# Will this change to a Trainium2 kernel pass its check?

The kernel runs 3 model parts in a row (bertl, mixerl, mpt1b) on the 8 cores of one Trainium2 chip. It is written with Tile and Bass and kept as a source tree under src/, which a build step joins into one file. The check builds it, runs it in the instruction-level simulator with the race detector on, and compares the outputs with a reference. The source before the change passes.

## The change

~~~diff
--- a/src/bertl/residual.py
+++ b/src/bertl/residual.py
@@ -1,6 +1,6 @@
 from src.bertl.config import GROUPS, ROWS
 from src.common import norms
-from src.common.ctx import ALU
+from src.common.ctx import ALU, BF
 from src.common.section import Section
 def own(k):
     a, s, add = k.a, k.s, k.nc.vector.tensor_tensor
@@ -8,13 +8,19 @@
         m = s.dve.mark(add(out=a[out][:], in0=a[x][:], in1=a[y][: a[x].shape[0]], op=ALU.add))
         s.ends(m, a[out], a[x], a[y])
         yield
+def halves(k, g):
+    both = k.a[ROWS[g][1]][: GROUPS[g][1]].bitcast(BF)
+    return both[:, :1024], both[:, 1024:]
 def keep(k, g):
-    a = k.a
+    a, v = k.a, k.nc.vector
     rows = GROUPS[g][1]
     sn, tn, i, _ = ROWS[g]
     mean, r = a[f"ln{i}"][:rows, 12:13], a[f"ln{i}"][:rows, 16:17]
     x, t = a[sn][:rows], a[tn][:rows]
+    high, low = halves(k, g)
     with Section(k, "keep" + g) as s:
-        m = norms.affine(k, s.dve, x, t, x, mean, r, a["r_ga"][:rows], a["r_bab"][:rows])
+        s.dve.wait(norms.affine(k, s.dve, x, t, x, mean, r, a["r_ga"][:rows], a["r_bab"][:rows]))
+        s.dve.wait(s.dve.mark(v.tensor_copy(out=high, in_=x)))
+        m = s.dve.mark(v.tensor_tensor(out=low, in0=x, in1=high, op=ALU.subtract))
         s.ends(m, a[sn], a[tn], a[f"ln{i}"], a["r_ga"], a["r_bab"])
 
--- a/src/bertl/secondnorm.py
+++ b/src/bertl/secondnorm.py
@@ -1,7 +1,16 @@
 from src.bertl.config import EPS, GROUPS, ROWS, SUMS
+from src.bertl.residual import halves
 from src.common import norms
 from src.common.ctx import ALU
 from src.common.section import Section
+def add_kept(k, g):
+    nc, a = k.nc, k.a
+    rows = GROUPS[g][1]
+    with Section(k, "add_kept" + g) as s:
+        for n in range(2):
+            for i, part in enumerate(halves(k, g)):
+                mm = nc.tensor.matmul(a.pairs[SUMS][:rows, n, :], lhsT=a["ident"][:rows, :rows], rhs=part[:, n * 512 : (n + 1) * 512], start=i == 0, stop=False)
+        s.ends(s.pe.mark(mm), a.pairs[SUMS], a["ident"], a[ROWS[g][1]])
 def add_up(k, g, js):
     nc, a = k.nc, k.a
     tiles, rows = GROUPS[g]
@@ -10,22 +19,23 @@
             bank = a.pairs[SUMS][:rows, n, :]
             for j in js:
                 rhs = a[f"rp{j}"][:, n * 512 : (n + 1) * 512]
-                mm = nc.tensor.matmul(bank, lhsT=a["sel" + g][:, j - tiles[0], :], rhs=rhs, start=j == tiles[0], stop=j == tiles[-1])
+                mm = nc.tensor.matmul(bank, lhsT=a["sel" + g][:, j - tiles[0], :], rhs=rhs, start=False, stop=j == tiles[-1])
         m = s.pe.mark(mm)
         s.ends(m, a.pairs[SUMS], a["sel" + g], *(a[f"rp{j}"] for j in js))
 def second_norm(k, g):
-    nc, a = k.nc, k.a
+    a = k.a
     rows = GROUPS[g][1]
-    sn, tn, i, _ = ROWS[g]
-    ln, y0 = a[f"ln{2 + i}"], a["y0" + g]
+    sn, _, i, _ = ROWS[g]
+    x, t, ln, y0 = a.pairs[SUMS][:rows], a[sn][:rows], a[f"ln{2 + i}"], a["y0" + g]
     with Section(k, "second_norm" + g) as s:
-        marks = []
-        for n in range(2):
-            x = a[sn][:rows, n * 512 : (n + 1) * 512]
-            m = s.dve.mark(nc.vector.tensor_tensor(out=x, in0=a.pairs[SUMS][:rows, n, :], in1=x, op=ALU.add))
-            marks.append(norms.half_stats(k, ln, n, x, m))
+        marks = [norms.half_stats(k, ln, n, x[:, n, :]) for n in range(2)]
+        mean, r, m, p = norms.moments(k, ln, rows, EPS, *marks)
+        t2 = t.rearrange("p (n c) -> p n c", n=2)
+        gain = a["r_gm"][:rows].rearrange("p (n c) -> p n c", n=2)
+        s.dve.wait(m)
+        m = s.dve.mark(k.nc.vector.scalar_tensor_tensor(out=t2, in0=x, scalar=mean, in1=gain, op0=ALU.subtract, op1=ALU.mult))
         s.ends(m, a.pairs[SUMS])
-        mean, r, m, p = norms.moments(k, ln, rows, EPS, *marks)
-        m = norms.affine(k, s.dve, y0[:], a[tn][:rows], a[sn][:rows], mean, r, a["r_gm"][:rows], a["r_bm"][:rows], m, p)
-        s.ends(m, ln, a[tn], a[sn], y0, a["r_gm"], a["r_bm"])
+        s.dve.wait(m, p)
+        m = s.dve.mark(k.nc.vector.scalar_tensor_tensor(out=y0[:], in0=t, scalar=r, in1=a["r_bm"][:rows], op0=ALU.mult, op1=ALU.add))
+        s.ends(m, ln, a[sn], y0, a["r_gm"], a["r_bm"])
 
--- a/src/mixerl/channelnorm.py
+++ b/src/mixerl/channelnorm.py
@@ -5,18 +5,24 @@
 from src.mixerl.config import COL, EPS
 def norm(k):
     nc, a = k.nc, k.a
-    ln = a["ln5"]
+    ln, pair = a["ln5"], a.pairs[3]
     with Section(k, "channel_norm") as s:
-        marks = []
-        for n in range(2):
-            c = slice(n * 512, (n + 1) * 512)
-            m = s.dve.mark(nc.vector.tensor_tensor(out=a["x1m"][:, c], in0=a["ot"][:, c], in1=a["y0A"][:, c], op=ALU.add))
-            marks.append(norms.half_stats(k, ln, n, a["x1m"][:, c], m))
+        c, full = [slice(n * 512, (n + 1) * 512) for n in range(2)], []
+        for x, last in (("y0A", False), ("ot", True)):
+            for n in range(2):
+                full.append(s.pe.mark(nc.tensor.matmul(pair[:96, n, :], lhsT=a["ident"][:96, :96], rhs=a[x][:, c[n]], start=not last, stop=last)))
+        def keep(n, *after):
+            s.act.wait(*after)
+            return s.act.mark(nc.scalar.copy(out=a["x1m"][:, c[n]], in_=pair[:96, n, :]))
+        marks = [norms.half_stats(k, ln, 0, pair[:96, 0, :], full[2])]
+        marks.append(norms.half_stats(k, ln, 1, pair[:96, 1, :], keep(1, full[3])))
+        kept = keep(0, marks[0])
         mean, r, _, m = norms.moments(k, ln, 96, EPS, *marks)
         for n in range(2):
-            c = slice(n * 512, (n + 1) * 512)
-            m = norms.center(k, s.dve, a["n1"][:, c], a["x1m"][:, c], mean, r, m)
-        s.ends(m, a["x1m"], a["ot"], a["y0A"], ln, a["n1"])
+            m = norms.center(k, s.dve, a["n1"][:, c[n]], pair[:96, n, :], mean, r, m, kept)
+        s.ends(full[3], a["ot"], a["y0A"], a["ident"])
+        s.ends(kept, a["x1m"], pair)
+        s.ends(m, ln, a["n1"], pair)
 def flip(k):
     a = k.a
     parts = [(slice(0, 64), lambda f: a["n1T0"][:, f, :]), (slice(64, 96), lambda f: a["n1T1"][:, f, :])]
--- a/src/schedule.py
+++ b/src/schedule.py
@@ -72,7 +72,7 @@
 def second_link(k):
     a = k.a
     outs = [a[n][:] for n in ("allxB", *(f"rp{j}" for j in range(6)), "ht", "ot")]
-    with Link(k, "tokens", 10, [*outs, k.every[0][0:768, :]]) as link:
+    with Link(k, "tokens", 9, outs) as link:
         mpt1b_loads.up(k)
         for j in range(6):
             for m in range(2 * j, 2 * j + 2) if j < 2 else ():
@@ -87,6 +87,7 @@
             send_part(k, link, f"rp{j}", f"part{j}")
         for m in range(2):
             up(k, "wu", "allxB", "hidB", m, "bertl")
+        secondnorm.add_kept(k, "A")
         for tiles in ([0, 1, 2, 3], [4], [5]):
             secondnorm.add_up(k, "A", tiles)
         secondnorm.second_norm(k, "A")
@@ -97,19 +98,18 @@
         warm(k, 4, 0)
         for j in (6, 7):
             down(k, "wd", "hidB", j - 6, f"part{j}")
-        warm(k, 7, 0)
+        warm(k, 12, 0)
         tokenmix.up(k)
         tokenmix.down(k)
         link.scatter(a["ot"][:], a["o2"][:], "R (S q) j c -> S (j q) (R c)", hold=True, S=8, q=16)
-        for j in (8, 9):
-            down(k, "wd", "hidB", j - 6, f"part{j}")
-        warm(k, 10, 0)
-        channelnorm.norm(k)
-        rows_out(k, link, 0, 0, 6, a["y0A"][:])
 def third_link(k):
     a = k.a
     outs = ("alln0", "alln1", *(f"mrp{j}" for j in range(6)), *(f"rp{j}" for j in range(6, 10)), "palln")
-    with Link(k, "channels", 13, [a[n][:] for n in outs]) as link:
+    with Link(k, "channels", 14, [*(a[n][:] for n in outs), k.every[0][0:768, :]]) as link:
+        for j in (8, 9):
+            down(k, "wd", "hidB", j - 6, f"part{j}")
+        rows_out(k, link, 0, 0, 6, a["y0A"][:])
+        channelnorm.norm(k)
         channelnorm.flip(k)
         for c in range(2):
             link.gather(a[f"alln{c}"][:], a[f"n1T{c}"][:], "R p k t -> S p R k t", hold=True)
@@ -137,6 +137,7 @@
             unit(j, 1)
         for m in range(1, 4):
             unit((1, m), 1)
+        secondnorm.add_kept(k, "B")
         secondnorm.add_up(k, "B", [6, 7, 8, 9])
         finish.finish(k, 0, lambda made: norm.norm(k, made))
         unit(4, 0)
~~~

## Review

The change moves sums onto the PSUM tile pairs[3], named by SUMS, and rewrites the calls to half_stats, center and affine. Where in src are these names defined and used, and which sections touch the PSUM pairs?

~~~text
$ grep -rnE 'SUMS|pairs|def (half_stats|moments|center|affine)' src
src/mpt1b/norm.py:16:            bank = a.pairs[2][:, half, :256]
src/mpt1b/norm.py:27:            s.ends(e, a.pairs[2])
src/mpt1b/finish.py:10:                c, bank = slice(512 * n, 512 * n + 512), a.pairs[2][:16, n, :]
src/mpt1b/finish.py:16:        s.ends(e, a["odd"], a.pairs[2])
src/mpt1b/finish.py:27:        s.ends(e, a[f"y2_{i}"], a["odd"], a.pairs[2 + i % 4 // 2])
src/bertl/secondnorm.py:1:from src.bertl.config import EPS, GROUPS, ROWS, SUMS
src/bertl/secondnorm.py:10:            bank = a.pairs[SUMS][:rows, n, :]
src/bertl/secondnorm.py:15:        s.ends(m, a.pairs[SUMS], a["sel" + g], *(a[f"rp{j}"] for j in js))
src/bertl/secondnorm.py:25:            m = s.dve.mark(nc.vector.tensor_tensor(out=x, in0=a.pairs[SUMS][:rows, n, :], in1=x, op=ALU.add))
src/bertl/secondnorm.py:27:        s.ends(m, a.pairs[SUMS])
src/bertl/config.py:8:SUMS = 3
src/bertl/probs.py:20:            mm = nc.tensor.matmul(a.pairs[i][:, h, cols], lhsT=a[f"k{h}"][:, 128 * key : 128 * key + 128], rhs=a[f"q{h}"][:, queries], start=True, stop=True)
src/bertl/probs.py:22:    e = s.act.mark(nc.scalar.activation(out=a[f"p{slot}"][:, :, :w], in_=a.pairs[i][:, :, :w], func=ACT.Exp, scale=0.125))
src/bertl/outproj.py:12:        bank = a.pairs[pair][:rows, n, :]
src/bertl/outproj.py:26:        m = s.dve.mark(nc.vector.tensor_tensor(out=a[sn][:rows, c], in0=a.pairs[pair][:rows, n, :], in1=a["xb" + g][:, c], op=ALU.add))
src/bertl/outproj.py:43:        s.ends(m, a.pairs[pair], a["cols0"])
src/bertl/outproj.py:49:        s.ends(k.free[2], a["q0"], a["q1"], a.pairs[1])
src/bertl/outproj.py:52:        s.ends(m, a["nrmA"], a.pairs[ROWS["A"][3]])
src/bertl/outproj.py:57:        s.ends(m, a["nrmB"], a.pairs[ROWS["B"][3]])
src/bertl/attention.py:67:                s.ends(mark, a.pairs[bank // 2])
src/common/flip.py:4:    banks, full = [a.pairs[pair][:, half, : 4 * rows] for half in range(2)], []
src/common/warm.py:6:        out = a.pairs[pair][:, 0, :].rearrange("p (a b) -> p a b", a=4)
src/common/warm.py:9:        s.ends(s.pe.mark(mm), a["ones"], a.pairs[pair])
src/common/arena.py:30:        self.pairs = [nc.alloc_psum_tensor(f"pair{i}", [128, 2, 512], F32) for i in range(4)]
src/common/arena.py:37:        return self.pairs[i // 2][:, i % 2, :]
src/common/mlp.py:12:        bank = a.pairs[i][:, 0, :n]
src/common/mlp.py:21:        s.ends(e, a.pairs[i], hid, *([cols] if cols is not None else []))
src/common/mlp.py:28:            bank = a.pairs[i][:, n, :]
src/common/mlp.py:34:            s.ends(s.act.mark(nc.scalar.copy(out=out, in_=bank)), a.pairs[i], part)
src/common/consts.py:44:        s.ends(m, a[vecs], a[cols], a["ident"], a.pairs[bank // 2])
src/common/norms.py:2:def half_stats(k, ln, h, src, *after):
src/common/norms.py:6:def moments(k, ln, rows, eps, *after):
src/common/norms.py:16:def center(k, line, out, src, mean, r, *after):
src/common/norms.py:19:def affine(k, line, out, t, src, mean, r, gain, bias, m=None, p=None):
src/mixerl/tokenmix.py:15:        s.ends(e, a["h1"], a["cols1"], a.pairs[2], a.pairs[3])
src/mixerl/tokenmix.py:33:        s.ends(e, a["cols1"], a.pairs[2])
src/mixerl/channelnorm.py:28:                s.ends(m, a.pairs[3], a["cols1"])
src/mixerl/finish.py:10:            bank, rhs = a.pairs[pair][rows, n, :], a[f"mrp{j}"][:, n * 512 : (n + 1) * 512]
src/mixerl/finish.py:23:            m = s.dve.mark(nc.vector.tensor_tensor(out=a["y1"][rows, c], in0=a.pairs[pair][rows, n, :], in1=a["x1m"][rows, c], op=ALU.add))
src/mixerl/finish.py:25:        s.ends(m, a["x1m"], a.pairs[pair])
~~~

The grep showed the pairs are allocated at src/common/arena.py:30 and the four statistics helpers are defined at src/common/norms.py:2, 6, 16 and 19. Do the helpers wait on the marks that the new calls pass or omit, and which engine does each use?

~~~text
$ cat -n src/common/norms.py | sed -n '1,50p'
1	from src.common.ctx import ALU
2	def half_stats(k, ln, h, src, *after):
3	    s = k.s
4	    s.dve.wait(*after)
5	    return s.dve.mark(k.nc.vector.bn_stats(out=ln[: src.shape[0], 6 * h : 6 * h + 6], in_=src))
6	def moments(k, ln, rows, eps, *after):
7	    s = k.s
8	    mean, var, v, r = (ln[:rows, i : i + 1] for i in (12, 13, 14, 16))
9	    s.dve.wait(*after)
10	    m = s.dve.mark(k.nc.vector.bn_aggr(out=ln[:rows, 12:14], in_=ln[:rows, 0:12].rearrange("p (c s) -> p c s", s=6)))
11	    s.pool.wait(m)
12	    s.pool.wait(s.pool.mark(k.nc.gpsimd.tensor_scalar(out=v, in0=var, scalar1=eps, scalar2=None, op0=ALU.add)))
13	    p = s.pool.mark(k.nc.gpsimd.tensor_tensor(out=r, in0=v, in1=k.a["power"][:rows], op=ALU.pow))
14	    s.ends(p, k.a["power"])
15	    return mean, r, m, p
16	def center(k, line, out, src, mean, r, *after):
17	    line.wait(*after)
18	    return line.mark(line.eng.tensor_scalar(out=out, in0=src, scalar1=mean, scalar2=r, op0=ALU.subtract, op1=ALU.mult))
19	def affine(k, line, out, t, src, mean, r, gain, bias, m=None, p=None):
20	    line.wait(m)
21	    m = line.mark(line.eng.scalar_tensor_tensor(out=t, in0=src, scalar=mean, in1=gain, op0=ALU.subtract, op1=ALU.mult))
22	    line.wait(m, p)
23	    return line.mark(line.eng.scalar_tensor_tensor(out=out, in0=t, scalar=r, in1=bias, op0=ALU.mult, op1=ALU.add))
~~~

The first grep placed the PSUM allocation at src/common/arena.py:30 and bank selection at line 37. What are the dtype and the tile placement?

~~~text
$ cat -n src/common/arena.py | sed -n '1,70p'
1	from src.common.ctx import BF, F32, I32
2	BASE = 16512
3	SIZE = 212800
4	BYTES = {BF: 2, F32: 4, I32: 4}
5	def plan_of(layers):
6	    plan = {}
7	    for rows in layers:
8	        for name, row in rows.items():
9	            assert name not in plan, name
10	            plan[name] = row
11	    return plan
12	def check(plan):
13	    spans = []
14	    for name, (off, shape, dt, first, last) in plan.items():
15	        size = BYTES[dt]
16	        for n in shape[1:]:
17	            size *= n
18	        assert off % 32 == 0 and off + size <= SIZE, (name, off, size)
19	        spans.append((off, off + size, first, last, name))
20	    spans.sort()
21	    for i, (lo, hi, first, last, name) in enumerate(spans):
22	        for lo2, hi2, first2, last2, name2 in spans[i + 1 :]:
23	            if lo2 >= hi:
24	                break
25	            assert last < first2 or last2 < first, f"{name} [{lo}, {hi}) and {name2} [{lo2}, {hi2}) share bytes in one phase"
26	class Arena:
27	    def __init__(self, nc, plan):
28	        check(plan)
29	        self.nc, self.plan, self.placed = nc, plan, {}
30	        self.pairs = [nc.alloc_psum_tensor(f"pair{i}", [128, 2, 512], F32) for i in range(4)]
31	    def __getitem__(self, name):
32	        if name not in self.placed:
33	            off, shape, dt, _, _ = self.plan[name]
34	            self.placed[name] = self.nc.alloc_sbuf_tensor_at(name, list(shape), dt, offset=BASE + off)
35	        return self.placed[name]
36	    def bank(self, i):
37	        return self.pairs[i // 2][:, i % 2, :]
~~~

norms.py:4, 9, 17 and 20 wait on what the caller passes, line 12 waits on a mark made in moments itself, line 22 waits on the caller's p and on affine's own new mark, and half_stats with no mark adds no wait of its own. arena.py:12-25 asserts that the planned byte lifetimes are disjoint, and lines 30-37 hold eight F32 banks. Hazards opened: a[tn] and a[sn] outliving their planned phase, a second writer in pair 3, dropped waits, link counts, and operand types. In what order do the schedule's lines place the users of pair 3 and the links?

~~~text
$ cat -n src/schedule.py | sed -n '38,117p'
38	        mixerl_loads.weights(k)
39	        k.pid = tc.nc.sync.partition_id()
40	        first_link(k)
41	        second_link(k)
42	        third_link(k)
43	        fourth_link(k)
44	def up(k, w, x, hid, m, layer):
45	    k.stream.drip()
46	    cols, col = ("cols0", bertl.COL["b_up"]) if layer == "bertl" else ("cols1", mixerl.COL["b_c0up"])
47	    mlp.up(k, k.a[w], k.a[x], k.a[hid], m, k.a[cols], col)
48	def down(k, w, hid, j, part):
49	    k.stream.drip()
50	    mlp.down(k, k.a[w], k.a[hid], j, k.a[part])
51	def send_part(k, link, dst, src):
52	    link.scatter(k.a[dst][:], k.a[src][:], "R (S q) n -> S (R q) n", S=8)
53	def first_link(k):
54	    a = k.a
55	    with Link(k, "attention", 4, [a[n][:] for n in ("recvA", "recvB", "allxA0", "allxA1")]) as link:
56	        group_a(k)
57	        link.scatter(a["recvA"][:], a["mixA"][:], "R p S t -> S p R t")
58	        warm(k, 8, 3)
59	        outproj.project_a(k)
60	        group_b(k, lambda k: outproj.flip(k, "A"))
61	        first = link.gather(a["allxA0"][:], a["x1TA"][:, 0], "R p k t -> S p R k t", hold=None)
62	        link.scatter(a["recvB"][:], a["mixB"][:], "R p S t -> S p R t")
63	        k.nc.scalar.preload_act_table_set("gelu_apprx_tanh_and_others")
64	        residual.keep(k, "A")
65	        warm(k, 12, 0)
66	        link.landed(first)
67	        link.gather(a["allxA1"][:], a["x1TA"][:, 1], "R p k t -> S p R k t", hold=True)
68	        for m in range(3):
69	            up(k, "wu", "allxA0", "hidA0", m, "bertl")
70	        outproj.project_b(k)
71	        up(k, "wu", "allxA0", "hidA0", 3, "bertl")
72	def second_link(k):
73	    a = k.a
74	    outs = [a[n][:] for n in ("allxB", *(f"rp{j}" for j in range(6)), "ht", "ot")]
75	    with Link(k, "tokens", 10, [*outs, k.every[0][0:768, :]]) as link:
76	        mpt1b_loads.up(k)
77	        for j in range(6):
78	            for m in range(2 * j, 2 * j + 2) if j < 2 else ():
79	                up(k, "wu", "allxA1", "hidA1", m, "bertl")
80	            if j == 0:
81	                outproj.flip_b(k)
82	                link.gather(a["allxB"][:], a["x1TB"][:], "R p k t -> S p R k t")
83	                consts.columns(k, "vecs1", "cols1", 6)
84	                consts.selectors(k)
85	                residual.keep(k, "B")
86	            down(k, "wd", f"hidA{j // 3}", j % 3, f"part{j}")
87	            send_part(k, link, f"rp{j}", f"part{j}")
88	        for m in range(2):
89	            up(k, "wu", "allxB", "hidB", m, "bertl")
90	        for tiles in ([0, 1, 2, 3], [4], [5]):
91	            secondnorm.add_up(k, "A", tiles)
92	        secondnorm.second_norm(k, "A")
93	        tokennorm.norm(k)
94	        link.scatter(a["ht"][:], a["h"][:], "R (j q) (S c) -> S (R q) j c", S=8, q=16)
95	        for m in range(2, 4):
96	            up(k, "wu", "allxB", "hidB", m, "bertl")
97	        warm(k, 4, 0)
98	        for j in (6, 7):
99	            down(k, "wd", "hidB", j - 6, f"part{j}")
100	        warm(k, 7, 0)
101	        tokenmix.up(k)
102	        tokenmix.down(k)
103	        link.scatter(a["ot"][:], a["o2"][:], "R (S q) j c -> S (j q) (R c)", hold=True, S=8, q=16)
104	        for j in (8, 9):
105	            down(k, "wd", "hidB", j - 6, f"part{j}")
106	        warm(k, 10, 0)
107	        channelnorm.norm(k)
108	        rows_out(k, link, 0, 0, 6, a["y0A"][:])
109	def third_link(k):
110	    a = k.a
111	    outs = ("alln0", "alln1", *(f"mrp{j}" for j in range(6)), *(f"rp{j}" for j in range(6, 10)), "palln")
112	    with Link(k, "channels", 13, [a[n][:] for n in outs]) as link:
113	        channelnorm.flip(k)
114	        for c in range(2):
115	            link.gather(a[f"alln{c}"][:], a[f"n1T{c}"][:], "R p k t -> S p R k t", hold=True)
116	        channelnorm.keep(k)
117	        warm(k, 28, 0)
~~~

The same arena lines name a plan of offset, shape, type, first and last phase per tile. Which rows of src define ot, x1m, s and t tiles, and ROWS, with their phases and types?

~~~text
$ grep -rnE 'ROWS =|GROUPS =|: ?\([0-9]+, ?[\[(]|ROWS\[|^(HEAD|EPS|COL)|"A":|"B":|ln[0-9{]' src/bertl
src/bertl/secondnorm.py:19:    sn, tn, i, _ = ROWS[g]
src/bertl/secondnorm.py:20:    ln, y0 = a[f"ln{2 + i}"], a["y0" + g]
src/bertl/config.py:3:GROUPS = {"A": (range(6), 96), "B": (range(6, 10), 64)}
src/bertl/config.py:4:EPS = 1e-5
src/bertl/config.py:6:COL = {"b_q": 0, "b_k": 1, "b_up": 2, "g_a": 6, "b_a": 14}
src/bertl/config.py:7:ROWS = {"A": ("s", "t", 0, 3), "B": ("s2", "t2", 1, 2)}
src/bertl/plan.py:3:    "part": (4384, (128, 10, 2, 2), F32, 0, 1),
src/bertl/plan.py:4:    "bv": (4544, (128, 128), BF, 0, 0),
src/bertl/plan.py:5:    "neg": (4800, (128, 10, 2), F32, 0, 0),
src/bertl/plan.py:6:    "wo": (34816, (128, 8, 1024), BF, 0, 2),
src/bertl/plan.py:7:    "hidB": (38912, (128, 4, 4, 128), BF, 3, 3),
src/bertl/plan.py:8:    "wu": (51200, (128, 8, 512), BF, 0, 3),
src/bertl/plan.py:9:    "wd": (59392, (128, 4, 1024), BF, 0, 3),
src/bertl/plan.py:10:    "recvA": (86016, (128, 8, 96), BF, 0, 1),
src/bertl/plan.py:11:    "recvB": (87552, (128, 8, 64), BF, 0, 2),
src/bertl/plan.py:12:    "y0B": (86016, (64, 1024), BF, 4, 5),
src/bertl/plan.py:13:    "allxA0": (88576, (128, 8, 8, 48), BF, 0, 2),
src/bertl/plan.py:14:    "allxA1": (94720, (128, 8, 8, 48), BF, 0, 2),
src/bertl/plan.py:15:    "allxB": (100864, (128, 8, 8, 64), BF, 0, 3),
src/bertl/plan.py:16:    "xT0": (129536, (128, 8, 640), BF, 0, 0),
src/bertl/plan.py:17:    "xT1": (139776, (128, 8, 640), BF, 0, 0),
src/bertl/plan.py:18:    "s": (133632, (128, 1024), F32, 1, 3),
src/bertl/plan.py:19:    "t": (137728, (128, 1024), F32, 1, 3),
src/bertl/plan.py:20:    "s2": (141824, (128, 1024), F32, 1, 4),
src/bertl/plan.py:21:    "x1TA": (206336, (128, 2, 8, 48), BF, 1, 1),
src/bertl/plan.py:22:    "t2": (145920, (128, 1024), F32, 2, 4),
src/bertl/plan.py:23:    "wq": (150016, (128, 8, 128), BF, 0, 0),
src/bertl/plan.py:24:    "wk": (152064, (128, 8, 128), BF, 0, 0),
src/bertl/plan.py:25:    "wv": (154112, (128, 8, 128), BF, 0, 0),
src/bertl/plan.py:26:    "q0": (156160, (128, 1280), BF, 0, 1),
src/bertl/plan.py:27:    "q1": (158720, (128, 1280), BF, 0, 1),
src/bertl/plan.py:28:    "k0": (161280, (128, 1280), BF, 0, 1),
src/bertl/plan.py:29:    "k1": (163840, (128, 1280), BF, 0, 1),
src/bertl/plan.py:30:    "v": (168960, (128, 10, 256), BF, 0, 1),
src/bertl/plan.py:31:    "nm": (174080, (128, 10, 128), BF, 0, 1),
src/bertl/plan.py:32:    "mixA": (176640, (128, 8, 96), BF, 0, 1),
src/bertl/plan.py:33:    "mixB": (178176, (128, 8, 64), BF, 0, 1),
src/bertl/plan.py:34:    "xbA": (183808, (96, 1024), F32, 0, 1),
src/bertl/plan.py:35:    "xbB": (187904, (64, 1024), F32, 0, 2),
src/bertl/plan.py:36:    "xoA": (202240, (96, 1024), BF, 0, 1),
(59 lines in all)
~~~

The schedule moves down of part8 and part9, which read hidB and wd, behind the opening of the third link, while bertl/plan.py:7 and 9 end both in phase 3; t and s also end there. x1m and ot were not in those rows. Which tiles in the remaining plan share these bytes in phase 4 and later?

~~~text
$ grep -rnE '^ *"[A-Za-z0-9_]+": \([0-9]+, |^class Link|^class Section|def plan|": \([0-9]+' src/mixerl
src/mixerl/plan.py:3:    "wtu": (6144, (128, 6, 512), BF, 0, 3),
src/mixerl/plan.py:4:    "wtd": (12288, (128, 4, 768), BF, 0, 3),
src/mixerl/plan.py:5:    "cwu": (18432, (128, 8, 512), BF, 0, 4),
src/mixerl/plan.py:6:    "cwd": (26624, (128, 4, 1024), BF, 0, 4),
src/mixerl/plan.py:7:    "r_gt": (79872, (96, 1024), BF, 0, 4),
src/mixerl/plan.py:8:    "r_bt": (81920, (96, 1024), BF, 0, 4),
src/mixerl/plan.py:9:    "r_bcd": (83968, (96, 1024), BF, 0, 4),
src/mixerl/plan.py:10:    "ht": (4544, (128, 6, 128), BF, 1, 3),
src/mixerl/plan.py:11:    "ot": (194048, (96, 1024), BF, 1, 3),
src/mixerl/plan.py:12:    "x1m": (183808, (96, 1024), F32, 3, 4),
src/mixerl/plan.py:13:    "h": (187904, (96, 1024), BF, 3, 3),
src/mixerl/plan.py:14:    "h1": (189952, (128, 4, 128), BF, 3, 3),
src/mixerl/plan.py:15:    "o2": (190976, (128, 6, 128), BF, 3, 3),
src/mixerl/plan.py:16:    "n1": (196096, (96, 1024), BF, 3, 3),
src/mixerl/plan.py:17:    "n1T0": (206848, (128, 8, 64), BF, 3, 4),
src/mixerl/plan.py:18:    "n1T1": (207872, (128, 8, 32), BF, 3, 4),
src/mixerl/plan.py:19:    "alln0": (88576, (128, 8, 8, 64), BF, 3, 4),
src/mixerl/plan.py:20:    "alln1": (96768, (128, 8, 8, 32), BF, 3, 4),
src/mixerl/plan.py:21:    "mhid0": (109056, (128, 4, 4, 128), BF, 4, 4),
src/mixerl/plan.py:22:    "mhid1": (113152, (128, 4, 2, 128), BF, 4, 4),
src/mixerl/plan.py:23:    "y1": (204800, (96, 1024), BF, 4, 5),
~~~

The third Link opens with 14 instead of 13 and takes the row output. Where do the lines of Link and Section stand that give the count its meaning and the outs their waits?

~~~text
$ grep -rnE 'class (Link|Section)|def |outs|clear|wait_ge|then_inc|phase' src/common/link.py
grep: src/common/link.py: No such file or directory
~~~

mixerl/plan.py:10-22 gave x1m phases 3 to 4 over xbA bytes, ot 1 to 3, and alln0 and alln1 from 88576 to 100864, below allxB. The lines did not show rp, mrp or Link; src/common/link.py does not exist. Which file defines Link and Section, and which plan rows that start in phase 4 or later can overlap wd, hidB, ot or t?

~~~text
$ grep -rnE '(BF|F32|I32), [4-9], [4-9]\)|(^ +\*\*|for).*[{]?m?rp|"y0A"|"part[89{]|f"part|"palln"|class (Link|Section)|def rows_out|"(ident|nrmA|ones)": \(|for j in .*(BF|F32)' src
src/mpt1b/plan.py:3:    "odd": (6144, (16, 2, 1024), BF, 4, 5),
src/mpt1b/plan.py:4:    "palln": (127488, (128, 8, 8, 32), BF, 4, 5),
src/mpt1b/plan.py:5:    "fold0": (137728, (128, 512), F32, 4, 4),
src/mpt1b/plan.py:6:    "fold1": (139776, (128, 512), F32, 4, 4),
src/mpt1b/plan.py:7:    "phid": (96768, (128, 8, 2, 128), BF, 5, 5),
src/mpt1b/plan.py:8:    "pn": (117248, (96, 1024), BF, 5, 5),
src/mpt1b/plan.py:9:    "pnT": (119296, (128, 8, 32), BF, 5, 5),
src/mpt1b/plan.py:12:    PLAN[f"pwd{_i}"] = (_at, (128, 8, 512), BF, 4, 5)
src/mpt1b/plan.py:16:    PLAN[f"prp{_i}"] = (100864 + 1024 * _i, (128, 512), BF, 5, 5)
src/mpt1b/plan.py:17:    PLAN[f"ppart{_i}"] = (109056 + 1024 * _i, (128, 512), BF, 5, 5)
src/mpt1b/plan.py:18:    PLAN[f"y2_{_i}"] = (67584 + 1024 * _i, (16, 512), BF, 5, 5)
src/bertl/plan.py:12:    "y0B": (86016, (64, 1024), BF, 4, 5),
src/bertl/plan.py:39:    "nrmA": (196096, (96, 1024), BF, 1, 1),
src/bertl/plan.py:44:    "y0A": (209408, (96, 1024), BF, 2, 4),
src/bertl/plan.py:55:    PLAN[f"part{_j}"] = (109056 + 2048 * _j, (128, 1024), BF, 2, 3)
src/bertl/plan.py:58:    PLAN[f"part{6 + _j}"] = (43008 + 2048 * _j, (128, 1024), BF, 3, 4)
src/bertl/plan.py:59:    PLAN[f"rp{6 + _j}"] = (100864 + 2048 * _j, (128, 1024), BF, 4, 4)
src/schedule.py:74:    outs = [a[n][:] for n in ("allxB", *(f"rp{j}" for j in range(6)), "ht", "ot")]
src/schedule.py:86:            down(k, "wd", f"hidA{j // 3}", j % 3, f"part{j}")
src/schedule.py:87:            send_part(k, link, f"rp{j}", f"part{j}")
src/schedule.py:99:            down(k, "wd", "hidB", j - 6, f"part{j}")
src/schedule.py:105:            down(k, "wd", "hidB", j - 6, f"part{j}")
src/schedule.py:108:        rows_out(k, link, 0, 0, 6, a["y0A"][:])
src/schedule.py:111:    outs = ("alln0", "alln1", *(f"mrp{j}" for j in range(6)), *(f"rp{j}" for j in range(6, 10)), "palln")
src/schedule.py:119:            send_part(k, link, f"rp{j}", f"part{j}")
src/schedule.py:145:        link.gather(a["palln"][:], a["pnT"][:], "R p k t -> S p R k t", hold=True)
src/schedule.py:157:            mlp.up(k, a[f"pwu{m // 4}"], a["palln"], a["phid"], m, None, 0, wm=m % 4)
src/common/section.py:25:class Section:
src/common/output.py:2:def rows_out(k, link, i, first, last, src):
src/common/plan.py:3:    "ident": (0, (128, 128), BF, 0, 5),
src/common/plan.py:4:    "ones": (256, (128, 128), BF, 0, 5),
src/common/exchange.py:2:class Link:
src/mixerl/channelnorm.py:13:            m = s.dve.mark(nc.vector.tensor_tensor(out=a["x1m"][:, c], in0=a["ot"][:, c], in1=a["y0A"][:, c], op=ALU.add))
src/mixerl/channelnorm.py:19:        s.ends(m, a["x1m"], a["ot"], a["y0A"], ln, a["n1"])
src/mixerl/plan.py:21:    "mhid0": (109056, (128, 4, 4, 128), BF, 4, 4),
src/mixerl/plan.py:22:    "mhid1": (113152, (128, 4, 2, 128), BF, 4, 4),
src/mixerl/plan.py:23:    "y1": (204800, (96, 1024), BF, 4, 5),
src/mixerl/plan.py:26:    PLAN[f"mpart{_j}"] = (115200 + 2048 * _j, (128, 1024), BF, 4, 4)
src/mixerl/plan.py:27:    PLAN[f"mrp{_j}"] = (_at, (128, 1024), BF, 4, 4)
src/mixerl/tokennorm.py:6:    x, ln = a["y0A"], a["ln4"]
~~~

The grep found Link at src/common/exchange.py:2 and Section at src/common/section.py:25; the plan has rp6 from 100864, and mrp and pwd at a computed address. How does exchange.py count the sends and admit the peers into outs?

~~~text
$ cat -n src/common/exchange.py | sed -n '1,80p'
1	from src.common import layout
2	class Link:
3	    def __init__(self, k, name, sends, outs):
4	        self.k, self.name, self.n = k, name, 0
5	        self.guard = k.tc.collective(replica_groups=layout.GROUPS, shared_outs=outs, sems=sends)
6	    def __enter__(self):
7	        self.cc = self.guard.__enter__()
8	        self.k.link = self
9	        return self
10	    def __exit__(self, *exc):
11	        assert exc[0] or self.n == len(self.cc.sems), (self.name, self.n)
12	        return self.guard.__exit__(*exc)
13	    def take(self):
14	        self.n += 1
15	        return self.cc.sems[self.n - 1]
16	    def _send(self, out, in_, hold, **word):
17	        sem = self.take()
18	        inc = self.cc.remote_dma_broadcast_einops(out, in_, remote_sem=sem, **word)
19	        if hold is not None:
20	            self.cc.wait_inc(sem, inc, acquire=[out], block_collective=hold)
21	        return sem, inc, out
22	    def landed(self, send):
23	        sem, inc, out = send
24	        self.cc.wait_inc(sem, inc, acquire=[out], block_collective=True)
25	    def scatter(self, out, in_, pattern, hold=False, **sizes):
26	        return self._send(out, in_, hold, rearrange=pattern, sizes=sizes or None)
27	    def gather(self, out, in_, pattern, hold=False, **sizes):
28	        return self._send(out, in_, hold, repeat=pattern, sizes=sizes or None)
~~~

The schedule prints only the first lines of the third link and the plan prints mrp at an unprinted _at. Which addresses do the loops of the plans give, and which pieces of section.py decide the order?

~~~text
$ grep -rnE 'for _i, _at|for _j, _at|_at in|enumerate\(\(?[0-9]|def (ends|wait|mark|__enter__|__exit__|drip)|self\.(ends|w|held)|tile_|pool\.tile|release|k\.every|link\.(gather|scatter|row|send)|nc\..*dma_start|k\.stream' src
src/mpt1b/plan.py:11:for _i, _at in enumerate((187904, 196096, 51200, 59392)):
src/mpt1b/loads.py:2:    k.stream.later(k.ins["mpt1b_w_up"], (k.a["pwu0"], 0), (k.a["pwu1"], 512))
src/mpt1b/loads.py:4:    k.stream.later(k.ins["mpt1b_w_down"], *((k.a[f"pwd{i}"], 512 * i) for i in range(4)))
src/main.py:5:def tile_stack_bertl_mixerl_mpt1b_kernel(tc, ins, outs):
src/bertl/loads.py:8:    k.stream.load(k.a[vecs], loads, queue)
src/bertl/loads.py:10:    a, ins, load = k.a, k.ins, k.stream.load
src/bertl/loads.py:22:    k.stream.load(k.a["bv"], [(k.a["bv"][0:1, :], k.ins["bertl_b_v"][:].unsqueeze(0))], k.nc.gpsimd)
src/bertl/loads.py:26:    a, ins, stream = k.a, k.ins, k.stream
src/schedule.py:26:    k.sems, k.stream = Sems(tc), stream.Stream(k)
src/schedule.py:27:    k.every = [tc.nc.dram_tensor(f"every{i}", list(o.shape), BF) for i, o in enumerate(outs)]
src/schedule.py:45:    k.stream.drip()
src/schedule.py:49:    k.stream.drip()
src/schedule.py:52:    link.scatter(k.a[dst][:], k.a[src][:], "R (S q) n -> S (R q) n", S=8)
src/schedule.py:57:        link.scatter(a["recvA"][:], a["mixA"][:], "R p S t -> S p R t")
src/schedule.py:61:        first = link.gather(a["allxA0"][:], a["x1TA"][:, 0], "R p k t -> S p R k t", hold=None)
src/schedule.py:62:        link.scatter(a["recvB"][:], a["mixB"][:], "R p S t -> S p R t")
src/schedule.py:67:        link.gather(a["allxA1"][:], a["x1TA"][:, 1], "R p k t -> S p R k t", hold=True)
src/schedule.py:75:    with Link(k, "tokens", 10, [*outs, k.every[0][0:768, :]]) as link:
src/schedule.py:82:                link.gather(a["allxB"][:], a["x1TB"][:], "R p k t -> S p R k t")
src/schedule.py:94:        link.scatter(a["ht"][:], a["h"][:], "R (j q) (S c) -> S (R q) j c", S=8, q=16)
src/schedule.py:103:        link.scatter(a["ot"][:], a["o2"][:], "R (S q) j c -> S (j q) (R c)", hold=True, S=8, q=16)
src/schedule.py:115:            link.gather(a[f"alln{c}"][:], a[f"n1T{c}"][:], "R p k t -> S p R k t", hold=True)
src/schedule.py:145:        link.gather(a["palln"][:], a["pnT"][:], "R p k t -> S p R k t", hold=True)
src/schedule.py:152:    every = [k.every[0][768:1280, :], k.every[1][:, :], k.every[2][:, :]]
src/schedule.py:156:            k.stream.drip()
src/schedule.py:167:            link.scatter(a[f"prp{i}"][:], a[f"ppart{i}"][:], "R (S x) n -> S (R x) n", S=8)
src/common/section.py:4:    def mark(self, inst):
src/common/section.py:8:    def wait(self, *marks):
src/common/section.py:11:                self.wait(*m)
src/common/section.py:28:    def __enter__(self):
src/common/section.py:36:        self.guard = self.k.tc.tile_critical(name=self.name, done=self.done)
src/common/section.py:39:    def ends(self, mark, *tensors):
src/common/section.py:47:    def __exit__(self, *exc):
src/common/output.py:3:    dst, out = (t[128 * first : 128 * last, :].rearrange("(j r q) c -> j r q c", r=8, q=16) for t in (k.every[i], k.outs[i]))
src/common/output.py:7:            k.nc.sync.dma_start(out=out[j, 0], in_=src[16 * j : 16 * j + 16, :])
src/common/output.py:11:        k.nc.sync.dma_start(out=k.outs[i][rows_, :], in_=k.every[i][rows_, :])
src/common/output.py:13:    return (t[128 * g : 128 * g + 128, cols].rearrange("(j r q) c -> j r q c", r=8, q=8) for t in (k.every[2], k.outs[2]))
src/common/output.py:21:            k.nc.sync.dma_start(out=out[j, 1:], in_=src[j, 1:])
src/common/home.py:16:                k.nc.gpsimd.dma_start(out=out, in_=in_)
src/common/stream.py:4:        self.k, self.n, self.ring, self.waiting = k, 0, None, []
(57 lines in all)
~~~

exchange.py:5 hands outs and the count to the collective, and line 11 demands equal numbers: 14 is 2 alln, 6 mrp, 4 rp, 1 palln and 1 row send if rows_out takes one. mpt1b/plan.py:11-12 puts a pwd tile at 59392, on wd. The lines did not show the address of mrp. Where does mrp lie, beside wd and hidB or on them?

~~~text
$ grep -rnE '_at|for _j' src/mixerl/plan.py
25:for _j, _at in enumerate((67584, 69632, 71680, 77824, 133632, 135680)):
27:    PLAN[f"mrp{_j}"] = (_at, (128, 1024), BF, 4, 4)
~~~

section.py:28-47 was named as the place of entry, ends and exit. Channel norm now ends pair 3 twice, once with kept and once with m, add_kept has no wait of its own, and second_norm passes no mark to half_stats. Do the section entry and ends order these accesses across engines?

~~~text
$ cat -n src/common/section.py | sed -n '1,60p'
1	class Line:
2	    def __init__(self, section, eng, sem):
3	        self.section, self.eng, self.sem, self.n, self.seen = section, eng, sem, 0, {}
4	    def mark(self, inst):
5	        inst.then_inc(self.sem, 1)
6	        self.n += 1
7	        return self, self.n
8	    def wait(self, *marks):
9	        for m in marks:
10	            if isinstance(m, list):
11	                self.wait(*m)
12	            elif m is not None and m[0].section is self.section and self.seen.get(m[0], 0) < m[1]:
13	                self.eng.wait_ge(m[0].sem, m[1])
14	                self.seen[m[0]] = m[1]
15	    def last(self):
16	        return (self, self.n) if self.n else None
17	class Sems:
18	    def __init__(self, tc):
19	        names = ("pe", "act", "dve", "pool")
20	        self.sets = [{n: tc.alloc_semaphore(f"{n}_{i}") for n in names} for i in range(3)]
21	        self.turn = 0
22	    def take(self):
23	        self.turn += 1
24	        return self.sets[self.turn % len(self.sets)]
25	class Section:
26	    def __init__(self, k, name):
27	        self.k, self.name = k, name
28	    def __enter__(self):
29	        nc, sems = self.k.nc, self.k.sems.take()
30	        self.pe = Line(self, nc.tensor, sems["pe"])
31	        self.act = Line(self, nc.scalar, sems["act"])
32	        self.dve = Line(self, nc.vector, sems["dve"])
33	        self.pool = Line(self, nc.gpsimd, sems["pool"])
34	        self.done, self.sole, self.rest = {}, set(), []
35	        self.k.s = self
36	        self.guard = self.k.tc.tile_critical(name=self.name, done=self.done)
37	        self.guard.__enter__()
38	        return self
39	    def ends(self, mark, *tensors):
40	        if mark[0].section is self:
41	            self.rest.append((mark, tensors))
42	    def makes(self, mark, *tensors):
43	        self.sole.add((mark[0], mark[1]))
44	        self._list(mark, tensors)
45	    def _list(self, mark, tensors):
46	        self.done.setdefault((mark[0].sem, mark[1]), []).extend(t[:] for t in tensors)
47	    def __exit__(self, *exc):
48	        if exc[0] is None:
49	            for (line, n), tensors in self.rest:
50	                if (line, n) in self.sole:
51	                    if (line, line.n) in self.sole:
52	                        line.wait(line.last())
53	                        line.mark(line.eng.nop())
54	                    n = line.n
55	                self._list((line, n), tensors)
56	            for line in (self.pe, self.act, self.dve, self.pool):
57	                if line.n:
58	                    self.done.setdefault((line.sem, line.n), [])
59	        return self.guard.__exit__(*exc)
~~~

mrp lies at 67584 and above, at or past the end of wd (59392 + 4 x 1024 x 2 = 67584), with two on s. Bodies of rows_out and of the collective were not read and stay open. Does the check accept the changed kernel?

## Verdict

1. The change keeps the residual as two BF halves in t and t2, adds them by matmul in pair 3, forms the channel sum there too, and moves part8, part9, row output and channel norm into the third link.
2. Halves: each row has 1024 F32, or 2048 BF, so both fit. Plan rows keep t to phase 3 and t2 to phase 4. In keep, waits order affine, high and low; high plus low loses little precision.
3. Pair 3: schedule lines place add_kept directly before add_up, and start is true for the high half of each bank alone. Section ends list the pair.
4. Channel norm: PE marks 3 and 4 close banks 0 and 1. DVE waits on mark 3 for bank 0; ACT waits on mark 4, and DVE waits on ACT for bank 1. kept waits on the first statistics; center waits on Pool and kept. section.py:39-55 retains both ends of the pair.
5. Third link bytes: hidB ends at 43008 and wd at 67584; alln starts at 88576, rp6 at 100864, palln at 127488, mrp at 67584 or higher. Those outs avoid the late reads. s, under mrp4 and mrp5, is last used in the second link by the printed calls.
6. Counts: 1+6+1+1=9, and 2+6+4+1+1=14, if rows_out takes one send.
7. Weightiest and open: the waits inside rows_out and the collective were not read; a block there is possible but unlikely. The likely outcome is a pass.

Forecast: passes.

## The check

~~~text
tile_stack_bertl_mixerl_mpt1b.py: 41 modules, 1389 lines
Relative error of output 0 in the simulator: 3.098e-03
Relative error of output 1 in the simulator: 4.518e-03
Relative error of output 2 in the simulator: 5.273e-03
1 passed
~~~

## What the pass rests on

The changed kernel passed, with errors of 3.098e-03 to 5.273e-03; that does not show why. The statistics of channel norm now read bank 0 of pair 3, written by PE inside the same section. Is full[2] the wait that this read needs?

In the channel_norm section, PE adds y0A and ot into bank 0 of pair 3, and DVE reads that bank in half_stats. The mark full[2], from the last matmul of bank 0, is the sole argument that makes norms.py:4 wait. Of the section's own marks, the first DVE wait on ACT comes later, for bank 1. Without full[2], bn_stats may read bank 0 while PE has still to write or is writing it, so nothing orders the read against both matmuls.

~~~diff
--- a/src/mixerl/channelnorm.py
+++ b/src/mixerl/channelnorm.py
@@ -14,7 +14,7 @@
         def keep(n, *after):
             s.act.wait(*after)
             return s.act.mark(nc.scalar.copy(out=a["x1m"][:, c[n]], in_=pair[:96, n, :]))
-        marks = [norms.half_stats(k, ln, 0, pair[:96, 0, :], full[2])]
+        marks = [norms.half_stats(k, ln, 0, pair[:96, 0, :])]
         marks.append(norms.half_stats(k, ln, 1, pair[:96, 1, :], keep(1, full[3])))
         kept = keep(0, marks[0])
         mean, r, _, m = norms.moments(k, ln, 96, EPS, *marks)
~~~

Data race: the build likely succeeds, and the race detector likely reports a RaceCondition in channel_norm on pair3 between the DVE bn_stats read and a PE matmul write of bank 0.

~~~text
tile_stack_bertl_mixerl_mpt1b.py: 41 modules, 1389 lines
E   concourse.bass_interp.WorkerRaceCondition: Worker process crashed during simulation: 1 (exit code 1), 2 (exit code 1), 3 (exit code 1), 4 (exit code 1), 5 (exit code 1), 6 (exit code 1), 7 (exit code 1), 8 (exit code 1)
E   Worker 1 raised bass_rust.PsumBankConflict: PSUM bank conflict (core 0): PE WRITE(pair3) and the earlier DVE READ(pair3) both use PSUM bank 6, partitions 0-31, and nothing orders them: the earlier instruction is DVE instruction #124 and engine PE is only synchronized with DVE instructions through #121. Two engines may not access one 2048-byte PSUM bank within the same 32-partition quadrant at the same time, reads included and whether or not their bytes overlap (here partitions 0-95 on DVE and 0-95 on PE): the bank is one single-ported RAM per partition and the hardware does not arbitrate. On trn2 the NEFF runs to completion and NRT reports TRAINIUM_NC_ERROR_TYPE_PSUM_COLLISION (NRT_EXEC_COMPLETED_WITH_ERR, code 1004), a colliding read can return corrupted data and a colliding Activation or DVE write is mostly dropped; measured for every pairing of a PE write, an Activation read or write and a DVE read or write in one block, clean across quadrants and across banks. Order the two with a semaphore wait, or put them on different banks. (neuron-cc's scheduler fences such pairs, in a p
E   Prior Instruction I-2137 : DVE BNStats wait:S[dve_0]>=18 out=[dt.float32@timed_kernel/ln5_2130_set:[[24, 96], [1, 6]]] in=[dt.float32@pair3_set:[[1024, 96], [1, 512]]]  update:S[dve_0]++1 layer=timed_kernel
E   Current Instruction I-2133 :  PE Matmult wait:S[pe_0]>=15 out=[dt.float32@pair3_set:[[1024, 96], [1, 512]]] in=[dt.bfloat16@timed_kernel/y0A_1713_set:[[1024, 96], [1, 512]], dt.bfloat16@timed_kernel/ident_184_set:[[128, 96], [1, 96]]] start_tensor_calc=True stop_tensor_calc=False tile_size=(128, 128) tile_position=(0, 0)  update:S[pe_0]++1 layer=timed_kernel
E   Prior READ AP: PhysicalAccessPattern(ap=[[1024, 96], [1, 512]], offset=0, dtype=dt.float32, dynamic_ap_info=None, memref='pair3', memsetref='pair3_set', shape_register=None, bass_ap=None)
E   Current WRITE AP: PhysicalAccessPattern(ap=[[1024, 96], [1, 512]], offset=0, dtype=dt.float32, dynamic_ap_info=None, memref='pair3', memsetref='pair3_set', shape_register=None, bass_ap=None)
E   Prior Instruction Traceback:
E     File "test_sim_stack_bertl_mixerl_mpt1b.py", line 1161, in test_tile_stack_bertl_mixerl_mpt1b
E       _rtest()
E     File "test_sim_stack_bertl_mixerl_mpt1b.py", line 867, in test_tile_stack_bertl_mixerl_mpt1b
E       _ret = tile_stack_bertl_mixerl_mpt1b_kernel(tc, ins, outs)
E     File "src/main.py:6, in tile_stack_bertl_mixerl_mpt1b_kernel
E       schedule__run(tc, ins, outs)
E     File "src/schedule.py:42, in schedule__run
E       schedule__third_link(k)
E     File "src/schedule.py:112, in schedule__third_link
E       mixerl_channelnorm__norm(k)
E     File "src/mixerl/channelnorm.py:17, in mixerl_channelnorm__norm
E       marks = [common_norms__half_stats(k, ln, 0, pair[:96, 0, :])]
E     File "src/common/norms.py:5, in common_norms__half_stats
E       return s.dve.mark(k.nc.vector.bn_stats(out=ln[: src.shape[0], 6 * h : 6 * h + 6], in_=src))
E   Current Instruction Traceback:
E     File "test_sim_stack_bertl_mixerl_mpt1b.py", line 1161, in test_tile_stack_bertl_mixerl_mpt1b
E       _rtest()
E     File "test_sim_stack_bertl_mixerl_mpt1b.py", line 867, in test_tile_stack_bertl_mixerl_mpt1b
E       _ret = tile_stack_bertl_mixerl_mpt1b_kernel(tc, ins, outs)
E     File "src/main.py:6, in tile_stack_bertl_mixerl_mpt1b_kernel
E       schedule__run(tc, ins, outs)
E     File "src/schedule.py:42, in schedule__run
E       schedule__third_link(k)
E     File "src/schedule.py:112, in schedule__third_link
E       mixerl_channelnorm__norm(k)
E     File "src/mixerl/channelnorm.py:13, in mixerl_channelnorm__norm
E       full.append(s.pe.mark(nc.tensor.matmul(pair[:96, n, :], lhsT=a["ident"][:96, :96], rhs=a[x][:, c[n]], start=not last, stop=last)))
E   (The other workers' errors are in this exception's `raised`, and on stderr.)
1 failed
~~~

## Why

In src/mixerl/channelnorm.py, PE matmuls sum y0A and ot into pair 3. For bank 0, half_stats receives full[2], the mark of that bank's last matmul, and src/common/norms.py:4 makes DVE wait on it before bn_stats reads. With full[2] alone removed, the run failed: worker 1 raised PsumBankConflict on the DVE read of pair3 and the PE matmul of y0A, which nothing ordered. That isolates this wait alone; the BF halves, the link counts and the moved row output were passed by the check together and not isolated.

In channel norm, the passing versions held with marks placing each half's statistics after the last write to the half they read, and the version without bank 0's mark failed.

Read before the verdict: src/common/norms.py:1-50, src/common/arena.py:1-70, src/schedule.py:38-117, src/common/exchange.py:1-80, src/common/section.py:1-60.
